# Will this change to a Trainium2 kernel pass its check?

The kernel runs 3 model parts in a row (granite350, mixerl, yuan) on the 8 cores of one Trainium2 chip. It is written with Tile and Bass and kept as a source tree under src/, which a build step joins into one file. The check builds it, runs it in the instruction-level simulator with the race detector on, and compares the outputs with a reference. The source before the change passes.

## The change

~~~diff
--- a/src/granite350/attention.py
+++ b/src/granite350/attention.py
@@ -9,10 +9,10 @@
 def run(S, nc, k):
     m, c, ar = k.g, k.consts, k.arena
     k.attn = st = State()
+    warm.keep(S, nc, k, 6, 8)
     for q, mark in enumerate(keys.turn(S, nc, k, 0, 4)):
         st.ready[q] = [mark]
     warm.keep(S, nc, k, 6, 6)
-    rotated = (S.pool, S.pool.mark(query.combine(nc.gpsimd, k, 1)))
     st.vx_ready = keys.values(S, nc, k)
     for t in scores.ORDER:
         scores.unit(S, nc, k, 0, t)
@@ -22,25 +22,30 @@
     for kv in range(4):
         units = [lambda t=t: scores.unit(S, nc, k, kv + 1, t) for t in scores.ORDER]
         if kv == 0:
-            between = units + nothing + [lambda: scores.rows(S, nc, k, 1)]
+            between = nothing + units + [lambda: (scores.rows(S, nc, k, 1), project(S, nc, k))]
         elif kv == 1:
-            between = [lambda: second(S, nc, k, rotated)] + units + [lambda: scores.rows(S, nc, k, 2)]
+            between = [lambda: turn(S, nc, k)] + units + [lambda: scores.rows(S, nc, k, 2)]
         elif kv == 2:
             between = units + nothing + [lambda: scores.rows(S, nc, k, 3)]
         else:
             between = nothing + [lambda: flip(S, nc, k, 0)] + 4 * nothing
         probs.head(S, nc, k, kv, between)
     nc.scalar.preload_act_table(ACT.Silu)
-    S.leave(S.pe, m.kall, m.kT, m.qT, m.mrow, m.vx, m.qr, m.mixN, c.ident, c.mask, c.maskT, c.zeros, *m.p)
+    S.leave(S.pe, m.hT, k.stream.tiles["w_q1"], m.kall, m.kT, m.qT, m.mrow, m.vx, m.qr, m.mixN, c.ident, c.mask, c.maskT, c.zeros, *m.p)
     S.leave(S.act, m.kT, m.qT, *m.p)
-    S.leave(S.dve, m.kT, m.qT, m.mrow, m.mixN, m.mixT, m.small)
+    S.leave(S.dve, m.kT, m.qT, m.mrow, m.mixN, m.mixT, m.small, m.rope_a, m.rope_b, k.cos, k.sin)
     S.leave(S.pool, m.qr, m.rope_a, m.rope_b)
-def second(S, nc, k, rotated):
+def project(S, nc, k):
+    st = k.attn
+    S.pe.wait(S.dve, st.max_done[6])
+    st.rotated = query.second(S, nc, k, 1)
+    st.bank1 = S.dve.n
+def turn(S, nc, k):
     st = k.attn
     S.pe.wait(S.dve, st.max_done[7])
     marks = keys.turn(S, nc, k, 1, 0)
-    marks += [query.turn(S, nc, k, kv, kv, rotated) for kv in (2, 3)]
-    st.ready[2] = st.ready[3] = marks
+    marks += [query.turn(S, nc, k, kv, kv, st.rotated) for kv in (2, 3)]
+    st.ready[2] = st.ready[3] = [*marks, (S.dve, st.bank1)]
 def flip(S, nc, k, kp):
     m, c, st = k.g, k.consts, k.attn
     S.pe.wait(S.dve, st.max_done[15])
--- a/src/granite350/mixout.py
+++ b/src/granite350/mixout.py
@@ -7,16 +7,16 @@
     m, c, ar, st = k.g, k.consts, k.arena, k.attn
     S.pe.wait(S.act, st.exp_done[19])
     done = []
-    for kp in range(2):
-        wo = k.stream.tiles[f"w_o{kp}"]
-        if kp:
+    for kp, n in ((0, 0), (1, None), (0, 1), (1, 0), (1, 1)):
+        if n is None:
             flip(S, nc, k, 1)
+            continue
         for mark in st.mix_ready[kp]:
             S.pe.wait(*mark)
-        for n in range(2):
-            for g in range(4):
-                last = nc.tensor.matmul(ar.bank(4 + n), lhsT=m.mixT[:, kp, g, :], rhs=wo[:, g, 512 * n : 512 * n + 512], start=kp + g == 0, stop=kp == 1 and g == 3)
-            done += [S.pe.mark(last)] * kp
+        wo = k.stream.tiles[f"w_o{kp}"]
+        for g in range(4):
+            last = nc.tensor.matmul(ar.bank(4 + n), lhsT=m.mixT[:, kp, g, :], rhs=wo[:, g, 512 * n : 512 * n + 512], start=kp + g == 0, stop=kp == 1 and g == 3)
+        done += [S.pe.mark(last)] * kp
     S.leave(S.pe, *[k.stream.tiles[f"w_o{n}"] for n in range(2)])
     rows, flips = [], []
     for n in range(2):
--- a/src/granite350/plan.py
+++ b/src/granite350/plan.py
@@ -46,8 +46,9 @@
     for q, n in enumerate(("w_k", "w_v")):
         kv.append((w[n].rearrange("(h p k) n -> p h (k n)", h=2, k=4), lambda t, q=q: t[:, q].rearrange("p (h k) n -> p h (k n)", h=2)))
     stream.add("wkv", [128, 2, 8, 256], kv)
-    for h in range(2):
-        stream.add(f"w_q{h}", [128, 4, 1024], [(rows("w_q", h), lambda t: t[:])])
+    for n in range(2):
+        parts = [(rows("w_q", h, slice(512 * n, 512 * n + 512)), lambda t, h=h: t[:, 4 * h : 4 * h + 4, :]) for h in range(2)]
+        stream.add(f"w_q{n}", [128, 8, 512], parts)
     wo = w["w_o"].rearrange("(kp kv g e) n -> kp kv e g n", kp=2, kv=2, g=4)
     for kp in range(2):
         stream.add(f"w_o{kp}", [128, 4, 1024], [(wo[kp, kv], lambda t, kv=kv: t[64 * kv : 64 * kv + 64]) for kv in range(2)])
--- a/src/granite350/query.py
+++ b/src/granite350/query.py
@@ -1,31 +1,28 @@
 from src.common import transpose, warm
+from src.common.matmul import accumulate
 from src.common.types import BF
 from src.granite350 import rope
-def project(S, nc, k):
+def first(S, nc, k):
     m, ar = k.g, k.arena
-    done = {}
-    for h in range(2):
-        wq = k.stream.tiles[f"w_q{h}"]
-        for i in range(4):
-            for n in range(2):
-                last = nc.tensor.matmul(ar.bank(n), lhsT=m.hT[:, 4 * h + i, :], rhs=wq[:, i, 512 * n : 512 * n + 512], start=h + i == 0, stop=h == 1 and i == 3)
-                if h == 1 and i == 3:
-                    done[n] = S.pe.mark(last)
-    warm.keep(S, nc, k, 5, 12)
-    S.dve.wait(S.pe, done[0])
-    S.dve.settle(products(nc, k, 0))
+    S.dve.wait(S.pe, project(S, nc, k, 0, 0))
+    warm.keep(S, nc, k, 5, 16)
+    S.dve.settle(products(nc, k, 0, 0))
     ready = (S.dve, S.dve.mark(combine(nc.vector, k, 0)))
     for kv in range(2):
         turn(S, nc, k, kv, 6 + kv, ready)
-    S.dve.wait(S.pe, done[1])
-    S.dve.mark(products(nc, k, 1))
-    k.consts.turn_rows(S, nc, ar.bank(4))
-    S.leave(S.pe, m.hT, m.qr, k.consts.ident, k.consts.zeros, ar.pairs[0], ar.pairs[2], ar.pairs[3], *[k.stream.tiles[f"w_q{n}"] for n in range(2)])
-    S.leave(S.dve, m.rope_a, m.rope_b, m.qr, m.qT, m.small, k.cos, k.sin, k.consts.cols, ar.pairs[0], ar.pairs[2], ar.pairs[3])
+    S.leave(S.pe, m.hT, m.qr, k.consts.ident, k.consts.zeros, ar.pairs[0], ar.pairs[2], ar.pairs[3], k.stream.tiles["w_q0"])
+    S.leave(S.dve, m.rope_a, m.rope_b, m.qr, m.qT, m.small, k.cos, k.sin, ar.pairs[0], ar.pairs[3])
     S.leave(S.act, m.qT, ar.pairs[3])
-def products(nc, k, n):
+def second(S, nc, k, bank):
+    S.dve.wait(S.pe, project(S, nc, k, 1, bank))
+    S.pool.wait(S.dve, S.dve.mark(products(nc, k, 1, bank)))
+    return S.pool, S.pool.mark(combine(nc.gpsimd, k, 1))
+def project(S, nc, k, n, bank):
+    wq = k.stream.tiles[f"w_q{n}"]
+    return accumulate(S, nc, k.arena.bank(bank), [(k.g.hT[:, i, :], wq[:, i, :]) for i in range(8)])
+def products(nc, k, n, bank):
     half = slice(512 * n, 512 * n + 512)
-    return rope.products(nc, k, k.arena.bank(n), k.g.rope_a[:, half], k.g.rope_b[:, half])
+    return rope.products(nc, k, k.arena.bank(bank), k.g.rope_a[:, half], k.g.rope_b[:, half])
 def combine(eng, k, n):
     half = slice(512 * n, 512 * n + 512)
     return rope.combine(eng, k.g.qr[:, half], k.g.rope_a[:, half], k.g.rope_b[:, half])
--- a/src/mixerl/channels.py
+++ b/src/mixerl/channels.py
@@ -6,11 +6,12 @@
 def norm(S, nc, k, tiles):
     m, c, ar = k.m, k.consts, k.arena
     stats = {j: m.small[:, 16 * j : 16 * j + 16] for j in tiles}
+    power = {}
     for j in tiles:
         S.pool.wait(S.dve, norms.mean_var(S, nc, m.x2full[:, :, j, :], stats[j]))
-    var = m.small[:, 16 * tiles[0] : 16 * tiles[-1] + 16].rearrange("p (j s) -> p j s", s=16)[:, :, 13]
-    S.dve.wait(S.pool, norms.rsqrt(S, nc, var, var, 1.0, C.EPS, c.half[:].broadcast_to((128, len(tiles)))))
+        power[j] = norms.rsqrt(S, nc, stats[j][:, 13:14], stats[j][:, 13:14], 1.0, C.EPS, c.half[:])
     for j in tiles:
+        S.dve.wait(S.pool, power[j])
         h = S.dve.mark(norms.apply(nc, m.hj[j][:].rearrange("p (c f) -> p c f", c=8), m.x2full[:, :, j, :], stats[j]))
         S.pe.wait(S.dve, h)
         out = ar.bank(NORM_BANKS[j]).bitcast(BF)
--- a/src/schedule.py
+++ b/src/schedule.py
@@ -57,23 +57,24 @@
         rows = (nc.sync, c.raw, k.sems["rows"], list(c.row_loads()))
         own = [(nc.sync, tile, k.sems[n], [(tile[:], src[:].unsqueeze(0).broadcast_to((128, 128)))]) for n, (tile, src) in k.rows.items()]
         cos, sin = (front.own_rows(k, n, t) for n, t in (("cos", k.cos), ("sin", k.sin)))
-        k.stream.batch(gains[0], front.own_rows(k, "x", g.x), "wkv", cos, sin, "w_q1", gains[1], rows, *own)
+        k.stream.batch(gains[0], front.own_rows(k, "x", g.x), "wkv", cos, sin, "w_q0")
         with k.beats.section("granite_front") as S:
             front.run(S, nc, k)
         ex.send(g.kall[:], g.kr[:], repeat="R (j i) f -> S (R i) j f", sizes={"i": 16})
         ex.send(g.vall[:], g.v[:], repeat="R (j i) f -> S (R i) j f", sizes={"i": 16})
         with k.beats.section("granite_query") as S:
-            query.project(S, nc, k)
-        k.stream.batch("y_in1", behind=(g.kall, g.vall))
+            query.first(S, nc, k)
+        k.stream.batch("w_q1", "w_o1", gains[1], rows, *own, "y_in0", behind=(g.kall, g.vall))
         with k.beats.section("granite_own") as S:
             attention.run(S, nc, k)
             mixout.run(S, nc, k)
             mlp.own(S, nc, k)
         ex.pair(g.xr[:], g.xo[:])
         k.stream.batch("y_in3")
-        fold(k, 0, 2, "pool")
         with k.beats.section("granite_other") as S:
             mlp.carry(k)
+            S.act.wait(S.dve, c.turn_rows(S, nc, k.arena.bank(3)))
+            yuan_fold.run(S, nc, k, (0, 1), S.pool, nc.gpsimd)
             mlp.hidden(S, nc, k, 1, lambda: yuan_fold.run(S, nc, k, (2, 3), S.dve, nc.vector))
             mlp.down(S, nc, k)
         ex.pair(g.got[:], g.part[:])
@@ -103,7 +104,7 @@
         with k.beats.section("mixer_second_up") as S:
             channels.second_up(S, nc, k)
         fold(k, 7, 8, "dve")
-        waiting(k, 6, 16)
+        waiting(k, 6, 40)
         with k.beats.section("mixer_output0") as S:
             output.run(S, nc, k, 0)
         ex.send(flat(m.y1[0]), m.y1o[0][:].rearrange("p j f -> p (j f)"), repeat="R p f -> S p R f")
~~~

## Review

The change moves query projection w_q1 into attention, moves turn_rows into granite_other, and reorders stream batches. In what order do the sections of src/schedule.py run, and which tiles do the batches load?

~~~text
$ cat -n src/schedule.py | sed -n '1,80p'
1	from contextlib import ExitStack
2	from types import SimpleNamespace
3	import concourse.bass as bass
4	from src.common.arena import CONST, RECV, Arena, Region
5	from src.common.consts import Consts
6	from src.common.exchange import Exchange
7	from src.common.section import Beats
8	from src.common.stream import Stream
9	from src.common import warm
10	from src.common.types import BF
11	from src.granite350 import attention, front, mixout, mlp, query
12	from src.granite350 import config as granite_config
13	from src.granite350 import plan as granite_plan
14	from src.mixerl import channels, hand, output, tokens
15	from src.mixerl import fold as mixer_fold
16	from src.mixerl import plan as mixer_plan
17	from src.yuan import fold as yuan_fold
18	from src.yuan import hidden
19	from src.yuan import norm as yuan_norm
20	from src.yuan import output as yuan_output
21	from src.yuan import plan as yuan_plan
22	def setup(tc, ins, stack):
23	    nc = tc.nc
24	    k = SimpleNamespace(nc=nc)
25	    k.arena = ar = Arena(nc, stack)
26	    k.w = {n.removeprefix("granite350_"): v for n, v in ins.items() if n.startswith("granite350_")}
27	    mw = {n.removeprefix("mixerl_"): v for n, v in ins.items() if n.startswith("mixerl_")}
28	    yw = {n.removeprefix("yuan_"): v for n, v in ins.items() if n.startswith("yuan_")}
29	    k.pid_sp, k.pid_pool = nc.sync.partition_id(), nc.gpsimd.partition_id()
30	    k.g, k.m, k.y = granite_plan.tensors(ar), mixer_plan.tensors(ar), yuan_plan.tensors(ar)
31	    region = Region(ar, CONST, RECV)
32	    k.consts = c = Consts(region, granite_config.BIG)
33	    k.cos, k.sin = region("cos", [128, 32], BF, 2), region("sin", [128, 32], BF, 2)
34	    k.g_t, k.b_t, k.b_dn = (region(n, [128, 128], BF, 2) for n in ("g_t", "b_t", "b_dn"))
35	    k.b_c16 = region("b_c16", [128, 8], BF, 2)
36	    k.rows = {"g_t": (k.g_t, mw["g_t0"]), "b_t": (k.b_t, mw["b_t0"]), "b_dn": (k.b_dn, mw["b_c0down"])}
37	    k.g_a, k.g_m = (c.gain(k.w[n], granite_plan.ORDER) for n in ("g_a", "g_m"))
38	    k.g_c, k.b_c = (c.gain(mw[n], "(p k) -> p k") for n in ("g_c0", "b_c0"))
39	    k.b_tu, k.b_td, k.b_up, k.g_y = (c.turned(v) for v in (mw["b_tu0"], mw["b_td0"], mw["b_c0up"], yw["g_m"]))
40	    k.ss1, k.r1, k.ss2, k.r2 = (k.g.small[:, i : i + 1] for i in range(4))
41	    k.stream = Stream(ar, tc)
42	    granite_plan.loads(k.stream, k.w)
43	    mixer_plan.loads(k.stream, mw)
44	    yuan_plan.loads(k.stream, yw)
45	    k.beats = Beats(tc)
46	    k.sems = {n: tc.alloc_semaphore(f"in_{n}") for n in ("x", "cos", "sin", "gains", "late", "rows", *k.rows)}
47	    return k
48	def run(tc, ins, outs):
49	    nc = tc.nc
50	    with ExitStack() as stack:
51	        k = setup(tc, ins, stack)
52	        g, m, y, c = k.g, k.m, k.y, k.consts
53	        buffers = [g.kall, g.vall, g.xr, g.got, m.xt, m.ht, m.x2full, *m.got, *m.y1, *y.got, y.y0, *y.y2]
54	        stack.enter_context(tc.manual_schedule())
55	        ex = Exchange(tc, stack, buffers, 16)
56	        gains = [(eng, c.gains[i], k.sems[n], list(c.gain_loads(2 * i, 2 * i + 2))) for i, (eng, n) in enumerate(((nc.scalar, "gains"), (nc.sync, "late")))]
57	        rows = (nc.sync, c.raw, k.sems["rows"], list(c.row_loads()))
58	        own = [(nc.sync, tile, k.sems[n], [(tile[:], src[:].unsqueeze(0).broadcast_to((128, 128)))]) for n, (tile, src) in k.rows.items()]
59	        cos, sin = (front.own_rows(k, n, t) for n, t in (("cos", k.cos), ("sin", k.sin)))
60	        k.stream.batch(gains[0], front.own_rows(k, "x", g.x), "wkv", cos, sin, "w_q1", gains[1], rows, *own)
61	        with k.beats.section("granite_front") as S:
62	            front.run(S, nc, k)
63	        ex.send(g.kall[:], g.kr[:], repeat="R (j i) f -> S (R i) j f", sizes={"i": 16})
64	        ex.send(g.vall[:], g.v[:], repeat="R (j i) f -> S (R i) j f", sizes={"i": 16})
65	        with k.beats.section("granite_query") as S:
66	            query.project(S, nc, k)
67	        k.stream.batch("y_in1", behind=(g.kall, g.vall))
68	        with k.beats.section("granite_own") as S:
69	            attention.run(S, nc, k)
70	            mixout.run(S, nc, k)
71	            mlp.own(S, nc, k)
72	        ex.pair(g.xr[:], g.xo[:])
73	        k.stream.batch("y_in3")
74	        fold(k, 0, 2, "pool")
75	        with k.beats.section("granite_other") as S:
76	            mlp.carry(k)
77	            mlp.hidden(S, nc, k, 1, lambda: yuan_fold.run(S, nc, k, (2, 3), S.dve, nc.vector))
78	            mlp.down(S, nc, k)
79	        ex.pair(g.got[:], g.part[:])
80	        k.stream.batch("y_in7")
~~~

How does src/common/stream.py, which src/schedule.py imports, allocate a tile, which queue does a batch use, and what do the behind argument and unnamed stream tiles mean?

~~~text
$ cat -n src/common/stream.py | sed -n '1,80p'
1	from src.common.arena import SLOT, SLOTS
2	from src.common.types import BF
3	RINGS = 16
4	class Stream:
5	    def __init__(self, arena, tc):
6	        self.tc, self.nc, self.arena, self.n, self.batches = tc, tc.nc, arena, 0, 0
7	        self.sems = [tc.alloc_semaphore(f"ring{i}") for i in range(RINGS)]
8	        self.plan, self.tiles = [], {}
9	    def add(self, name, shape, parts):
10	        self.plan.append((name, shape, parts))
11	    def batch(self, *items, behind=()):
12	        self.batches += 1
13	        done = {}
14	        with self.tc.tile_critical(name=f"stream{self.batches}", done=done):
15	            if behind:
16	                self.nc.sync.keepalive_nop([self.nc.sync.lower_ap(b[:]) for b in behind])
17	            for item in items:
18	                for eng, tile, sem, copies in self._upto(item) if isinstance(item, str) else [item]:
19	                    for out, src in copies:
20	                        eng.dma_start(out=out, in_=src).then_inc(sem, 16)
21	                    done.setdefault((sem, 16 * len(copies)), []).extend([tile[:], *(b[:] for b in behind)])
22	                    behind = ()
23	    def _upto(self, last):
24	        name = None
25	        while name != last:
26	            name, shape, parts = self.plan[self.n]
27	            tile = self.tiles[name] = self.arena.place(name, shape, BF, SLOT * (self.n % SLOTS))
28	            yield self.nc.sync, tile, self.sems[self.n % RINGS], [(part(tile), src) for src, part in parts]
29	            self.n += 1
~~~

src/common/stream.py places each tile at SLOT times (n modulo SLOTS), issues its DMAs on nc.sync and uses ring semaphore n modulo 16. What is the complete stream order in src/granite350/plan.py, and where do its tensors lie?

~~~text
$ cat -n src/granite350/plan.py | sed -n '1,75p'
1	from types import SimpleNamespace
2	from src.common.arena import RECV
3	from src.common.types import BF, F32
4	ORDER = "(h p k) -> p h k"
5	def tensors(ar):
6	    def at(cell, name, shape, dtype=BF, at=0):
7	        return ar.cell(cell, "g_" + name, shape, dtype, at)
8	    return SimpleNamespace(
9	        x=at("x", "x", [128, 1024]),
10	        y0=at("y0", "y0", [128, 1024]),
11	        hT=at("hT", "hT", [128, 8, 128]),
12	        rope_a=at("rope_a", "rope_a", [128, 1024], F32),
13	        rope_b=at("rope_b", "rope_b", [128, 1024], F32),
14	        kr=at("kr", "kr", [128, 256]),
15	        v=at("v", "v", [128, 256]),
16	        qr=at("qr", "qr", [128, 1024]),
17	        vx=at("vx", "vx", [128, 8, 4, 65]),
18	        kT=at("kT", "kT", [128, 4, 8, 128]),
19	        qT=at("qT", "qT", [128, 4, 8, 4, 16]),
20	        p=[at("p", f"p{i}", [128, 512], at=1024 * i) for i in range(4)],
21	        mixT=at("mixT", "mixT", [128, 2, 4, 128]),
22	        mixN=at("mixN", "mixN", [128, 2, 4, 2, 64]),
23	        small=at("small", "small", [128, 64], F32),
24	        mrow=at("small", "mrow", [128, 16], at=256),
25	        junk0=at("mixT", "junk0", [128, 1024]),
26	        x1=at("rope_a", "x1", [128, 1024], F32),
27	        hidT=at("rope_b", "hidT", [128, 4, 4, 128]),
28	        x1b=at("qr", "x1b", [128, 1024]),
29	        xs=at("xs", "xs", [128, 1024]),
30	        xo=at("xo", "xo", [128, 1026]),
31	        sg=[at("p", f"sg{i}", [128, 512], F32, 2048 * i) for i in range(2)],
32	        hid=[at("mixN", f"hid{i}", [128, 512], at=1024 * i) for i in range(2)],
33	        junk=at("qT", "junk", [128, 1024]),
34	        part=at("part", "part", [128, 1024]),
35	        xr=ar.place("g_xr", [128, 1026], BF, RECV + 36352),
36	        got=ar.place("g_got", [128, 1024], BF, RECV + 36352 + 2080),
37	        kall=ar.place("g_kall", [128, 8, 256], BF, RECV),
38	        vall=ar.place("g_vall", [128, 8, 256], BF, RECV + 4096),
39	    )
40	def tile(x, t):
41	    return x.rearrange("p (h c k) -> p h k c", h=2, k=4)[:, t // 4, t % 4, :]
42	def loads(stream, w):
43	    def rows(name, h, cols=slice(0, 1024)):
44	        return w[name].rearrange("(h p k) n -> p h k n", h=2, k=4)[:, h, :, cols]
45	    kv = []
46	    for q, n in enumerate(("w_k", "w_v")):
47	        kv.append((w[n].rearrange("(h p k) n -> p h (k n)", h=2, k=4), lambda t, q=q: t[:, q].rearrange("p (h k) n -> p h (k n)", h=2)))
48	    stream.add("wkv", [128, 2, 8, 256], kv)
49	    for h in range(2):
50	        stream.add(f"w_q{h}", [128, 4, 1024], [(rows("w_q", h), lambda t: t[:])])
51	    wo = w["w_o"].rearrange("(kp kv g e) n -> kp kv e g n", kp=2, kv=2, g=4)
52	    for kp in range(2):
53	        stream.add(f"w_o{kp}", [128, 4, 1024], [(wo[kp, kv], lambda t, kv=kv: t[64 * kv : 64 * kv + 64]) for kv in range(2)])
54	    for name in ("w_gate", "w_up"):
55	        for h in range(2):
56	            stream.add(f"{name}{h}", [128, 4, 1024], [(rows(name, h), lambda t: t[:])])
57	    down = w["w_down"].rearrange("(f p k) n -> f p k n", f=2, k=4)
58	    for f in range(2):
59	        stream.add(f"w_down{f}", [128, 4, 1024], [(down[f], lambda t: t[:])])
~~~

The stream places tiles in slots through arena.place. What are SLOT, SLOTS, CONST, RECV, bank, pairs and place in src/common/arena.py?

~~~text
$ cat -n src/common/arena.py | sed -n '1,80p'
1	from src.common.types import F32, U8
2	SLOT, SLOTS = 8192, 13
3	RING, CONST, RECV, WORK = 0, 106496, 110592, 163328
4	END = 212832
5	CELLS = dict(
6	    x=2048, y0=2048, hT=2048, rope_a=4096, rope_b=4096, kr=512, v=512, qr=2048, vx=4160, kT=8192, qT=4096, p=4096,
7	    mixT=2048, mixN=2048, small=512, small2=512, xs=2080, xo=2080, part=2048,
8	)
9	class Arena:
10	    def __init__(self, nc, stack):
11	        self.nc = nc
12	        self.base = -(-nc.sbuf_base // 32) * 32
13	        stack.enter_context(nc.sbuf_tensor("arena", [128, END], U8))
14	        at, self.cells = WORK, {}
15	        for name, size in CELLS.items():
16	            self.cells[name] = (at, at + size)
17	            at += size
18	        assert at <= END, at
19	        self.pairs = [nc.alloc_psum_tensor(f"pair{i}", [128, 1024], F32) for i in range(4)]
20	    def place(self, name, shape, dtype, offset):
21	        return self.nc.alloc_sbuf_tensor_at(name, list(shape), dtype, offset=self.base + offset)
22	    def cell(self, cell, name, shape, dtype, at=0, wide=False):
23	        a, b = self.cells[cell]
24	        size = 4 if dtype == F32 else 2
25	        for d in shape[1:]:
26	            size *= d
27	        assert wide or a + at + size <= b, (name, at, size)
28	        return self.place(name, shape, dtype, a + at)
29	    def bank(self, i):
30	        return self.pairs[i // 2][:, 512 * (i % 2) : 512 * (i % 2) + 512]
31	class Region:
32	    def __init__(self, arena, start, end):
33	        self.arena, self.at, self.end = arena, start, end
34	    def __call__(self, name, shape, dtype, size):
35	        n = size
36	        for d in shape[1:]:
37	            n *= d
38	        t = self.arena.place(name, shape, dtype, self.at)
39	        self.at += -(-n // 32) * 32
40	        assert self.at <= self.end, (name, self.at, self.end)
41	        return t
~~~

plan.py gives the slots wkv 0, w_q0 1, w_q1 2, w_o0 3 and w_o1 4, and the bank functions cover four pairs of two banks. The change renames second of attention.py to turn and adds project, which calls the new query.second. With which banks and waits do the unchanged lines of src/granite350/attention.py work?

~~~text
$ cat -n src/granite350/attention.py | sed -n '1,80p'
1	from src.common import transpose, warm
2	from src.common.types import ACT, BF
3	from src.granite350 import keys, probs, query, scores
4	class State:
5	    def __init__(self):
6	        self.ready, self.vx_ready, self.packs = {}, 0, 0
7	        self.max_done, self.rows_done, self.exp_done, self.values_done = {}, {}, {}, {}
8	        self.normed, self.bank_free, self.mix_ready = {}, {}, {}
9	def run(S, nc, k):
10	    m, c, ar = k.g, k.consts, k.arena
11	    k.attn = st = State()
12	    for q, mark in enumerate(keys.turn(S, nc, k, 0, 4)):
13	        st.ready[q] = [mark]
14	    warm.keep(S, nc, k, 6, 6)
15	    rotated = (S.pool, S.pool.mark(query.combine(nc.gpsimd, k, 1)))
16	    st.vx_ready = keys.values(S, nc, k)
17	    for t in scores.ORDER:
18	        scores.unit(S, nc, k, 0, t)
19	    S.pe.wait(*st.ready[1][0])
20	    scores.rows(S, nc, k, 0)
21	    nothing = [lambda: None]
22	    for kv in range(4):
23	        units = [lambda t=t: scores.unit(S, nc, k, kv + 1, t) for t in scores.ORDER]
24	        if kv == 0:
25	            between = units + nothing + [lambda: scores.rows(S, nc, k, 1)]
26	        elif kv == 1:
27	            between = [lambda: second(S, nc, k, rotated)] + units + [lambda: scores.rows(S, nc, k, 2)]
28	        elif kv == 2:
29	            between = units + nothing + [lambda: scores.rows(S, nc, k, 3)]
30	        else:
31	            between = nothing + [lambda: flip(S, nc, k, 0)] + 4 * nothing
32	        probs.head(S, nc, k, kv, between)
33	    nc.scalar.preload_act_table(ACT.Silu)
34	    S.leave(S.pe, m.kall, m.kT, m.qT, m.mrow, m.vx, m.qr, m.mixN, c.ident, c.mask, c.maskT, c.zeros, *m.p)
35	    S.leave(S.act, m.kT, m.qT, *m.p)
36	    S.leave(S.dve, m.kT, m.qT, m.mrow, m.mixN, m.mixT, m.small)
37	    S.leave(S.pool, m.qr, m.rope_a, m.rope_b)
38	def second(S, nc, k, rotated):
39	    st = k.attn
40	    S.pe.wait(S.dve, st.max_done[7])
41	    marks = keys.turn(S, nc, k, 1, 0)
42	    marks += [query.turn(S, nc, k, kv, kv, rotated) for kv in (2, 3)]
43	    st.ready[2] = st.ready[3] = marks
44	def flip(S, nc, k, kp):
45	    m, c, st = k.g, k.consts, k.attn
46	    S.pe.wait(S.dve, st.max_done[15])
47	    S.pe.wait(S.dve, st.normed[2 * kp + 1])
48	    marks = []
49	    for half, (line, copy) in enumerate(((S.act, nc.scalar.copy), (S.dve, nc.vector.tensor_copy))):
50	        bank = k.arena.bank(2 * kp + half).bitcast(BF)
51	        srcs = [m.mixN[:, kp, t].rearrange("p a e -> p (a e)") for t in (2 * half, 2 * half + 1)]
52	        line.wait(S.pe, transpose.blocks(S, nc, c.ident, [bank[:, 0:128], bank[:, 128:256]], srcs))
53	        src = bank[:, 0:256].rearrange("p (j g i) -> p g j i", j=4, g=4)
54	        out = m.mixT[:, kp].rearrange("p g (j i) -> p g j i", j=8)[:, :, 4 * half : 4 * half + 4, :]
55	        marks.append((line, line.mark(copy(out, src))))
56	    st.mix_ready[kp] = marks
~~~

Old second turned keys on bank 0 and queries on banks 2 and 3. Which banks and counts does src/granite350/probs.py use?

~~~text
$ cat -n src/granite350/probs.py | sed -n '1,70p'
1	from src.common.types import ACT, ALU
2	from src.granite350 import config as C
3	PACKS = ((0,), (1,), (2, 6), (3, 7), (4, 5))
4	def spans(pack):
5	    at = 0
6	    for b in pack:
7	        yield b, at, 4 - b // 2
8	        at += 128 * (4 - b // 2)
9	def head(S, nc, k, kv, between):
10	    st = k.attn
11	    S.pe.wait(S.act, st.rows_done[kv])
12	    for i, pack in enumerate(PACKS):
13	        between[i]()
14	        _scores(S, nc, k, kv, pack)
15	        if i:
16	            _values(S, nc, k, kv, i - 1)
17	    between[-1]()
18	    _values(S, nc, k, kv, len(PACKS) - 1)
19	    _normalize(S, nc, k, kv)
20	def _scores(S, nc, k, kv, pack):
21	    m, c, st = k.g, k.consts, k.attn
22	    q = st.packs
23	    bank = k.arena.bank(4 + q % 2)
24	    S.pe.wait(S.act, st.exp_done.get(q - 2, 0))
25	    for b, at, n in spans(pack):
26	        rhs = m.qT[:, kv, 2 * (b // 2) :].rearrange("p j g i -> p (j g i)")
27	        nc.tensor.matmul(bank[:, at : at + 128 * n], lhsT=m.kT[:, kv, b, :], rhs=rhs, start=True, stop=False)
28	        last = nc.tensor.matmul(bank[:, at : at + 128], lhsT=c.ident[:], rhs=c.maskT[:, b % 2, :], start=False, stop=True)
29	    S.act.wait(S.pe, S.pe.mark(last))
30	    S.act.wait(S.pe, st.values_done.get(q - 4, 0))
31	    st.exp_done[q] = S.act.mark(nc.scalar.activation(m.p[q % 4][:], bank, ACT.Exp, scale=C.SCORE_SCALE))
32	    st.packs += 1
33	def context(k, kv):
34	    return k.arena.bank(6 + kv % 2)[:, 0:260].rearrange("p (t e) -> p t e", t=4)
35	def _values(S, nc, k, kv, i):
36	    m, st = k.g, k.attn
37	    q = len(PACKS) * kv + i
38	    out = context(k, kv)
39	    S.pe.wait(S.pool, st.vx_ready)
40	    S.pe.wait(S.act, st.exp_done[q])
41	    for b, at, n in spans(PACKS[i]):
42	        for t in range(4 - n, 4):
43	            a = at + 128 * (t - 4 + n)
44	            first, end = b + t == 0, i == len(PACKS) - 1 and (b, t) == (5, 3)
45	            last = nc.tensor.matmul(out[:, t, :], lhsT=m.p[q % 4][:, a : a + 128], rhs=m.vx[:, b, kv, :], start=first, stop=end)
46	    st.values_done[q] = S.pe.mark(last)
47	def _normalize(S, nc, k, kv):
48	    m, st = k.g, k.attn
49	    out = context(k, kv)
50	    S.dve.wait(S.pe, st.values_done[len(PACKS) * kv + len(PACKS) - 1])
51	    inv = m.small[:, 48 + 4 * (kv % 2) : 52 + 4 * (kv % 2)]
52	    S.dve.settle(nc.vector.reciprocal(inv, out[:, :, 64]))
53	    mul = nc.vector.tensor_tensor(m.mixN[:, kv // 2, :, kv % 2, :], out[:, :, 0:64], inv.unsqueeze(2).broadcast_to((128, 4, 64)), op=ALU.mult)
54	    st.normed[kv] = S.dve.mark(mul)
55	    st.bank_free[kv + 2] = (S.dve, st.normed[kv])
~~~

attention.py calls scores.unit and scores.rows before the first head and, through the list between, inside the heads. Which banks do they write, and which marks guard each reuse of a bank in src/granite350/scores.py?

~~~text
$ cat -n src/granite350/scores.py | sed -n '1,50p'
1	from src.common.types import ALU, AX
2	ORDER = (3, 2, 1, 0)
3	def unit(S, nc, k, kv, t):
4	    m, c, st = k.g, k.consts, k.attn
5	    u, turn = 4 * kv + t, 4 * kv + ORDER.index(t)
6	    pair, n = k.arena.pairs[turn % 2], 256 * (t + 1)
7	    S.pe.wait(S.dve, st.max_done.get(turn - 2, 0))
8	    for mark in st.ready[kv]:
9	        S.pe.wait(*mark)
10	    lhsT = m.qT[:, kv, 2 * t : 2 * t + 2].rearrange("p j g i -> p (j g i)")
11	    keys = m.kT[:, kv].rearrange("p b t -> p (b t)")
12	    for a in range(0, n, 512):
13	        b = min(a + 512, n)
14	        nc.tensor.matmul(pair[:, a:b], lhsT=lhsT, rhs=keys[:, a:b], start=True, stop=b < n)
15	    diag = pair[:, 256 * t : n]
16	    last = nc.tensor.matmul(diag, lhsT=c.ident[:], rhs=c.mask[:].rearrange("p b t -> p (b t)"), start=False, stop=True)
17	    S.dve.wait(S.pe, S.pe.mark(last))
18	    inst = nc.vector.tensor_reduce(m.mrow[:, u : u + 1], pair[:, 0:n], axis=AX.X, op=ALU.max, negate=True)
19	    st.max_done[turn] = S.dve.mark(inst)
20	def rows(S, nc, k, kv):
21	    m, c, st = k.g, k.consts, k.attn
22	    out = k.arena.bank(6 + kv % 2)[0:1, :]
23	    S.pe.wait(*st.bank_free.get(kv, (S.dve, 0)))
24	    S.pe.wait(S.dve, st.max_done[4 * kv + 3])
25	    for t in range(4):
26	        u = 4 * kv + t
27	        last = nc.tensor.matmul(out[:, 128 * t : 128 * t + 128], lhsT=m.mrow[:, u : u + 1], rhs=c.ident[:], start=True, stop=True)
28	    S.act.wait(S.pe, S.pe.mark(last))
29	    st.rows_done[kv] = S.act.mark(nc.scalar.copy(m.qT[64:65, kv].rearrange("p j g i -> p (j g i)"), out))
~~~

The attention files show project on bank 1 guarded by max_done[6] and later units by the bank1 mark. turn_rows moves from the query section to granite_other. Which engines do the columns of turn_rows come from, and what does it return and release in src/common/consts.py?

~~~text
$ cat -n src/common/consts.py | sed -n '1,75p'
1	import concourse.bass as bass
2	from src.common.types import ALU, BF, F32
3	class Consts:
4	    def __init__(self, region, big):
5	        self.big = big
6	        self.ident = region("ident", [128, 128], BF, 2)
7	        self.ident32 = region("ident32", [128, 128], F32, 4)
8	        self.tri = region("tri", [128, 128], BF, 2)
9	        self.maskT = region("maskT", [128, 2, 128], BF, 2)
10	        self.mask = region("mask", [128, 2, 128], BF, 2)
11	        self.half = region("half", [128, 1], F32, 4)
12	        self.zeros = region("zeros", [128, 256], BF, 2)
13	        self.raw = region("raw", [32, 128], BF, 2)
14	        self.gains = [region(f"gains{i}", [128, 16], BF, 2) for i in range(2)]
15	        self.cols = region("cols", [128, 64], F32, 4)
16	        self.gain_parts, self.row_parts = [], []
17	    def gain(self, src, order):
18	        i = len(self.gain_parts)
19	        self.gain_parts.append((self.gains[i // 2][:, 8 * (i % 2) : 8 * (i % 2) + 8], src.rearrange(order, p=128, k=8 if "h" not in order else 4)))
20	        return self.cols[:, 8 * i : 8 * i + 8]
21	    def turned(self, src):
22	        at, n = sum(b - a for a, b, _ in self.row_parts), src.shape[0] // 128
23	        self.row_parts.append((at, at + n, src))
24	        return self.cols[:, 32 + at : 32 + at + n]
25	    def gain_loads(self, a, b):
26	        for dst, src in self.gain_parts[a:b]:
27	            yield dst.rearrange("p (h k) -> p h k", h=2) if len(src.shape) == 3 else dst, src
28	    def row_loads(self):
29	        for a, b, src in self.row_parts:
30	            yield self.raw[a:b, :], src.rearrange("(k p) -> k p", p=128)
31	    def build(self, S, nc, pid):
32	        p, g, big = S.pool, nc.gpsimd, self.big
33	        p.settle(g.memset(self.ident[:], 0.0))
34	        ident = p.mark(g.affine_select(out=self.ident[:], in_=self.ident[:], compare_op=ALU.not_equal, fill=1.0, base=0, pattern=[[-1, 128]], channel_multiplier=1))
35	        g.memset(self.half[:], -0.5)
36	        g.memset(self.maskT[:, 0, :], 0.0)
37	        p.settle(g.memset(self.tri[:], 0.0))
38	        g.memset(self.maskT[:, 1, :], big)
39	        p.settle(g.affine_select(out=self.tri[:], in_=self.tri[:], compare_op=ALU.is_ge, fill=big, base=0, pattern=[[1, 128]], channel_multiplier=-1))
40	        own = self.tri[:, bass.ds(pid * 16, 16)].unsqueeze(1).broadcast_to((128, 4, 16))
41	        for b in range(2):
42	            mask = g.tensor_copy(self.maskT[:, b, 64 * b : 64 * b + 64].rearrange("p (g i) -> p g i", g=4), own)
43	        return ident, p.settle(mask)
44	    def turn_masks(self, S, nc, bank, mask):
45	        out = bank.bitcast(BF)[:, 0:256]
46	        S.pe.wait(S.pool, mask)
47	        for b in range(2):
48	            last = nc.tensor.transpose(out[:, 128 * b : 128 * b + 128], self.maskT[:, b, :], self.ident[:])
49	        S.dve.wait(S.pe, S.pe.mark(last))
50	        return S.dve.mark(nc.vector.tensor_copy(self.mask[:].rearrange("p b t -> p (b t)"), out))
51	    def turn_rows(self, S, nc, bank):
52	        n = self.row_parts[-1][1]
53	        out = bank.bitcast(BF)[:, 0:n]
54	        S.dve.wait(S.pe, S.pe.mark(nc.tensor.transpose(out, self.raw[0:n, :], self.ident[0:n, 0:n])))
55	        nc.vector.tensor_copy(self.cols[:, 16:32], self.gains[1][:])
56	        done = S.dve.settle(nc.vector.tensor_copy(self.cols[:, 32 : 32 + n], out))
57	        S.leave(S.pe, self.raw)
58	        S.leave(S.dve, self.gains[1])
59	        return done
~~~

The fold of parts 0 and 1 moves from its own section into granite_other and bears on turned gains. On what does src/yuan/fold.py wait, which tiles does it scale, and what does it leave?

~~~text
$ cat -n src/yuan/fold.py | sed -n '1,50p'
1	from src.common.types import ACT, ALU
2	def run(S, nc, k, blocks, line, eng):
3	    for i in blocks:
4	        w = k.stream.tiles[f"y_in{i}"]
5	        second = w[:, 2:4, :].rearrange("p a n -> p (a n)")
6	        first = w[:, 0:2, :].rearrange("p a n -> p (a n)")
7	        last = nc.scalar.activation(second, second, ACT.Copy, scale=k.g_y[:, 8 + i : 9 + i])
8	        if line is S.pool:
9	            last = nc.scalar.activation(first, first, ACT.Copy, scale=k.g_y[:, i : i + 1])
10	        line.wait(S.act, S.act.mark(last))
11	        if line is S.pool:
12	            line.mark(eng.tensor_tensor(first, first, second, op=ALU.add))
13	        else:
14	            line.mark(eng.scalar_tensor_tensor(first, first, k.g_y[:, i : i + 1], second, op0=ALU.mult, op1=ALU.add))
15	        S.leave(S.act, w, k.consts.cols)
16	        S.leave(line, w)
17	        if line is S.dve:
18	            S.leave(line, k.consts.cols)
~~~

granite_other runs carry of src/granite350/mlp.py before the two added calls, and hidden and down after them. Which banks, engines and marks do these functions use, and does any of them touch bank 3 before the columns are copied?

~~~text
$ cat -n src/granite350/mlp.py | sed -n '1,80p'
1	from src.common import transpose
2	from src.common.matmul import accumulate
3	from src.common.types import ACT, ALU, BF
4	from src.granite350 import config as C
5	from src.granite350.mixout import factors
6	def own(S, nc, k):
7	    m, ar = k.g, k.arena
8	    k.hid_ready, k.hidT_ready, k.flip_done, k.silu_done = {}, {}, {}, {}
9	    S.act.wait(S.pool, k.r2_ready)
10	    S.dve.wait(S.pool, k.r2_ready)
11	    hidden(S, nc, k, 0, ready=k.x1T_ready)
12	    S.leave(S.pe, m.xs, *[k.stream.tiles[f"{w}{h}"] for w in ("w_gate", "w_up") for h in range(2)], *ar.pairs)
13	    S.leave(S.dve, m.small, *m.hid, *m.sg, *ar.pairs)
14	    S.leave(S.act, m.small, *m.sg, *ar.pairs)
15	def carry(k):
16	    k.hid_ready = dict.fromkeys(k.hid_ready, 0)
17	    k.silu_done = dict.fromkeys(k.silu_done, 0)
18	def hidden(S, nc, k, b, fill=None, ready=(0, 0)):
19	    m = k.g
20	    rows, factor = ((m.xs, k.r2), (m.xr, factors(m.xr)))[b]
21	    for q, name in enumerate(("w_gate", "w_up")):
22	        marks = _products(S, nc, k, b, q, name, rows[:, 0:1024].rearrange("p (k t) -> p k t", k=8), ready)
23	        if b:
24	            S.leave(S.pe, *[k.stream.tiles[f"{name}{h}"] for h in range(2)])
25	        for n in range(2):
26	            (_silu, _product)[q](S, nc, k, 2 * b + n, marks[n], factor)
27	        if (b, q) == (1, 0):
28	            flip(S, nc, k, 0)
29	            flip(S, nc, k, 1)
30	            fill()
31	def _products(S, nc, k, b, q, name, rows, ready):
32	    marks = []
33	    for h in range(2):
34	        w = k.stream.tiles[f"{name}{h}"]
35	        S.pe.wait(S.dve, ready[h])
36	        for n in range(2):
37	            out = k.arena.bank(4 * b + 2 * q + n)
38	            marks.append(accumulate(S, nc, out, [(rows[:, 4 * h + i, :], w[:, i, 512 * n : 512 * n + 512]) for i in range(4)], first=h == 0, last=h == 1))
39	    return marks[2:]
40	def _silu(S, nc, k, f, mark, factor):
41	    m = k.g
42	    S.act.wait(S.pe, mark)
43	    S.act.wait(S.dve, k.hid_ready.get(f - 2, 0))
44	    bank = k.arena.bank(4 * (f // 2) + f % 2)
45	    k.silu_done[f] = S.act.mark(nc.scalar.activation(m.sg[f % 2][:], bank, ACT.Silu, scale=factor))
46	def _product(S, nc, k, f, mark, factor):
47	    m = k.g
48	    S.dve.wait(S.pe, mark)
49	    S.dve.wait(S.act, k.silu_done[f])
50	    S.dve.wait(S.pe, k.flip_done.get(f - 2, 0))
51	    bank = k.arena.bank(4 * (f // 2) + 2 + f % 2)
52	    k.hid_ready[f] = S.dve.mark(nc.vector.scalar_tensor_tensor(m.hid[f % 2][:], bank, factor, m.sg[f % 2][:], op0=ALU.mult, op1=ALU.mult))
53	def flip(S, nc, k, f):
54	    m, c = k.g, k.consts
55	    out = k.arena.bank(f).bitcast(BF)
56	    S.pe.wait(S.dve, k.hid_ready[f])
57	    S.pe.wait(S.act, k.silu_done[f])
58	    units = m.hid[f % 2][:].rearrange("p (c i) -> p i c", i=4)
59	    k.flip_done[f] = transpose.blocks(S, nc, c.ident, [out[:, 128 * i : 128 * i + 128] for i in range(4)], [units[:, i, :] for i in range(4)])
60	    line, copy = ((S.act, nc.scalar.copy), (S.dve, nc.vector.tensor_copy))[f % 2]
61	    line.wait(S.pe, k.flip_done[f])
62	    k.hidT_ready[f] = (line, line.mark(copy(m.hidT[:, f].rearrange("p k t -> p (k t)"), out[:, 0:512])))
63	def _down(S, nc, k, b, n):
64	    m = k.g
65	    for f in range(2):
66	        w = k.stream.tiles[f"w_down{f}"]
67	        S.pe.wait(*k.hidT_ready[2 * b + f])
68	        pairs = [(m.hidT[:, 2 * b + f, i, :], w[:, i, 512 * n : 512 * n + 512]) for i in range(4)]
69	        mark = accumulate(S, nc, k.arena.bank(4 + 2 * b + n), pairs, first=f == 0, last=f == 1)
70	    return mark
71	def down(S, nc, k):
72	    m, ar = k.g, k.arena
73	    S.pe.wait(S.act, k.silu_done[3])
74	    own = _down(S, nc, k, 0, 0)
75	    flip(S, nc, k, 2)
76	    flip(S, nc, k, 3)
77	    S.dve.wait(S.pe, own)
78	    S.dve.mark(nc.vector.scalar_tensor_tensor(m.x1[:, 0:512], ar.bank(4), C.RESIDUAL, m.x1[:, 0:512], op0=ALU.mult, op1=ALU.add))
79	    for n, line in enumerate((S.act, S.dve)):
80	        half = slice(512 * n, 512 * n + 512)
~~~

The slots of y_in0 and y_in1 depend on the stream entries that come before them, and src/schedule.py adds the mixer's loads before Yuan's. Where do the mixer tensors lie, and which stream entries and readers of the turned columns appear in src/mixerl?

~~~text
$ grep -rnE '\.cell\(|at\("|at\('"'"'|\.place\(|RECV|stream\.add|region\(|\.(g_c|b_c|b_tu|b_td|b_up|g_y|g_t|b_t|b_dn)\b' src/mixerl
src/mixerl/tokens.py:4:    for vec, op in ((k.g_t, ALU.mult), (k.b_t, ALU.add)):
src/mixerl/tokens.py:15:        gelu.append(S.act.mark(nc.scalar.activation(m.gt[:, n, :], out, ACT.Gelu_apprx_tanh, bias=k.b_tu[:, n : n + 1])))
src/mixerl/tokens.py:25:        last = nc.vector.scalar_tensor_tensor(m.x2b[:, j, :], ar.bank(4 + j)[:, 0:128], k.b_td[:, j : j + 1], m.xt[:, j, :], op0=ALU.add, op1=ALU.add)
src/mixerl/tokens.py:29:        last = nc.vector.scalar_tensor_tensor(m.x2[:, j, :], ar.bank(4 + j)[:, 0:128], k.b_td[:, j : j + 1], m.xt[:, j, :], op0=ALU.add, op1=ALU.add)
src/mixerl/tokens.py:31:    S.dve.mark(nc.vector.tensor_tensor(m.x2[:], m.x2[:], k.b_dn[:].unsqueeze(1).broadcast_to((128, 3, 128)), op=ALU.add))
src/mixerl/tokens.py:34:    S.leave(S.dve, m.ht, m.xt, m.x2, k.consts.cols, k.g_t, k.b_t, k.b_dn, *ar.pairs[2:4])
src/mixerl/plan.py:2:from src.common.arena import RECV
src/mixerl/plan.py:6:        return ar.cell(cell, "m_" + name, shape, dtype, at, wide)
src/mixerl/plan.py:8:        return ar.place("m_" + name, shape, BF, RECV + at)
src/mixerl/plan.py:10:        hn=at("x", "hn", [128, 1024]),
src/mixerl/plan.py:11:        hj=[at("kT", f"hj{i}", [128, 1024], at=2048 * i) for i in range(3)],
src/mixerl/plan.py:12:        hT=at("qT", "hT", [128, 8, 384], wide=True),
src/mixerl/plan.py:13:        gc=at("vx", "gc", [128, 4, 384]),
src/mixerl/plan.py:14:        x2b=at("vx", "x2b", [128, 3, 128], at=3072),
src/mixerl/plan.py:15:        part=[at("rope_a", "part0", [128, 8, 2, 128]), at("hT", "part1", [128, 8, 1, 128])],
src/mixerl/plan.py:16:        gt=at("mixT", "gt", [128, 4, 128]),
src/mixerl/plan.py:17:        x2=at("part", "x2", [128, 3, 128], F32),
src/mixerl/plan.py:18:        y1o=[at("kr", "y1o0", [128, 2, 128]), at("v", "y1o1", [128, 1, 128])],
src/mixerl/plan.py:19:        small=at("small2", "small", [128, 64], F32),
src/mixerl/plan.py:20:        b_up=at("small2", "b_up", [128, 4], F32, 256),
src/mixerl/plan.py:32:    stream.add("m_tok", [128, 3072], tok)
src/mixerl/plan.py:33:    stream.add("m_up", [128, 8, 512], [(w["w_c0up"].rearrange("(p k) n -> p k n", p=128), lambda t: t[:])])
src/mixerl/plan.py:34:    stream.add("m_down", [128, 4, 1024], [(w["w_c0down"].rearrange("(k p) n -> p k n", p=128), lambda t: t[:])])
src/mixerl/channels.py:33:        k.gelu_done.append(S.act.mark(nc.scalar.activation(m.gc[:, n, cols], out, ACT.Gelu_apprx_tanh, bias=m.b_up[:, n : n + 1])))
src/mixerl/channels.py:56:    S.leave(S.act, m.hT, m.gc, m.b_up, m.part[0], *ar.pairs)
src/mixerl/channels.py:64:    S.leave(S.act, m.gc, m.b_up, *ar.pairs[0:2])
src/mixerl/fold.py:5:    bias = S.dve.mark(nc.vector.tensor_copy(k.b_c16[:], k.b_c))
src/mixerl/fold.py:12:    nc.vector.tensor_tensor(m.b_up[:], out, k.b_up, op=ALU.add)
src/mixerl/fold.py:14:        last = nc.vector.tensor_scalar(w[:, i, :], w[:, i, :], k.g_c[:, i : i + 1], None, op0=ALU.mult)
src/mixerl/fold.py:17:    S.leave(S.dve, w, k.b_c16, m.b_up, k.consts.cols, ar.pairs[3])
~~~

The mixer adds m_tok, m_up and m_down. Old fold was its own section and y_in1 was loaded before granite_own. At which ring slots do the Yuan entries lie, which tensors does src/yuan place, and who reads y_in0 and y_in1 after the fold?

~~~text
$ grep -rnE 'stream\.add|y_in|\.place\(|\.cell\(|RECV|at\("|g_y|cols' src/yuan
src/yuan/plan.py:2:from src.common.arena import RECV
src/yuan/plan.py:7:        return ar.cell(cell, "y_" + name, shape, dtype, at)
src/yuan/plan.py:9:        return ar.place("y_" + name, shape, BF, RECV + at)
src/yuan/plan.py:11:        yT=at("rope_b", "yT", [128, 8, 256]),
src/yuan/plan.py:12:        rt=at("qr", "rt", [128, 2, 128], F32),
src/yuan/plan.py:13:        rb=at("qr", "rb", [128, 256], F32, 1024),
src/yuan/plan.py:14:        junk=[at("xs", "junk0", [128, 1024]), at("xo", "junk1", [128, 1024])],
src/yuan/plan.py:15:        hid=at("vx", "hid", [128, 6, 256]),
src/yuan/plan.py:16:        tg=[at("mixT", f"tg{i}", [128, 256], F32, 1024 * i) for i in range(2)],
src/yuan/plan.py:17:        tu=[at("mixN", f"tu{i}", [128, 256], F32, 1024 * i) for i in range(2)],
src/yuan/plan.py:18:        sg=[at("x", f"sg{i}", [128, 256], F32, 1024 * i) for i in range(2)],
src/yuan/plan.py:19:        part=[at("kT", f"part{i}", [128, 2048], at=4096 * i) for i in range(2)],
src/yuan/plan.py:20:        res=at("hT", "res", [128, 2, 256]),
src/yuan/plan.py:21:        out=[at("kr", "out0", [128, 256]), at("v", "out1", [128, 256])],
src/yuan/plan.py:22:        small=at("small", "small", [128, 8], F32),
src/yuan/plan.py:34:        stream.add(f"y_in{i}", [128, 4, C.OWN], parts)
src/yuan/plan.py:40:        stream.add(f"y_down{i}", [128, 2, C.DIM], parts)
src/yuan/fold.py:4:        w = k.stream.tiles[f"y_in{i}"]
src/yuan/fold.py:7:        last = nc.scalar.activation(second, second, ACT.Copy, scale=k.g_y[:, 8 + i : 9 + i])
src/yuan/fold.py:9:            last = nc.scalar.activation(first, first, ACT.Copy, scale=k.g_y[:, i : i + 1])
src/yuan/fold.py:14:            line.mark(eng.scalar_tensor_tensor(first, first, k.g_y[:, i : i + 1], second, op0=ALU.mult, op1=ALU.add))
src/yuan/fold.py:15:        S.leave(S.act, w, k.consts.cols)
src/yuan/fold.py:18:            S.leave(line, k.consts.cols)
src/yuan/hidden.py:8:    w = [k.stream.tiles[f"y_in{i}"] for i in range(8)]
~~~

src/yuan/plan.py line 34 adds y_in entries and the mixer adds m_tok, m_up and m_down, so y_in0 is entry 14 in slot 1 and y_in1 is entry 15 in slot 2. Unread: the bodies of norms.py, waiting and the Yuan readers in full. Does the changed kernel pass the whole check?

## Verdict

1. The second query half moves into attention, turn_rows and fold 0-1 into granite_other, and loads are regrouped.
2. Bank 1: turn 4 (1024 columns, pair 0) is its last user before project; turn 6 waits max_done[4], project waits max_done[6]. Turn 8 waits ready[2], which now holds bank1. Banks 0, 2 and 3 stay guarded by max_done[7].
3. rope_a, rope_b, qr: Pool waits for products.
4. Ring: w_q1 lies in slot 2 and is left after project. y_in1 is entry 15, also slot 2, and is now loaded after granite_own. y_in0 takes slot 1, w_q0, left in the query section.
5. Queue: batch 2 waits for kall and vall, sent before the query section, so no cycle was found.
6. turn_rows, bank 3: flip(3) waits hid_ready[3], a later DVE mark. ACT waits for the columns; Pool waits for ACT; DVE settled them.
7. mixout: each n starts at kp 0 and stops at kp 1; flip(1) uses banks 2 and 3.
8. Norm: apply waits power[j], which follows mean_var.
9. The greatest risk is the late w_q1 read and its slot, closed by step 4. The body of waiting was not read; its longer count likely costs time only.

Forecast: passes.

## The check

~~~text
tile_stack_granite350_mixerl_yuan.py: 37 modules, 1280 lines
Relative error of output 0 in the simulator: 1.540e-03
Relative error of output 1 in the simulator: 3.783e-03
Relative error of output 2 in the simulator: 4.907e-03
1 passed
~~~

## What the pass rests on

The check printed 1 passed, with relative errors below 5e-03. The wait of Pool on DVE in the new second of query.py orders the rotation behind the late products. How do the lines of second now stand in src/granite350/query.py?

~~~text
$ cat -n src/granite350/query.py | sed -n '1,40p'
1	from src.common import transpose, warm
2	from src.common.matmul import accumulate
3	from src.common.types import BF
4	from src.granite350 import rope
5	def first(S, nc, k):
6	    m, ar = k.g, k.arena
7	    S.dve.wait(S.pe, project(S, nc, k, 0, 0))
8	    warm.keep(S, nc, k, 5, 16)
9	    S.dve.settle(products(nc, k, 0, 0))
10	    ready = (S.dve, S.dve.mark(combine(nc.vector, k, 0)))
11	    for kv in range(2):
12	        turn(S, nc, k, kv, 6 + kv, ready)
13	    S.leave(S.pe, m.hT, m.qr, k.consts.ident, k.consts.zeros, ar.pairs[0], ar.pairs[2], ar.pairs[3], k.stream.tiles["w_q0"])
14	    S.leave(S.dve, m.rope_a, m.rope_b, m.qr, m.qT, m.small, k.cos, k.sin, ar.pairs[0], ar.pairs[3])
15	    S.leave(S.act, m.qT, ar.pairs[3])
16	def second(S, nc, k, bank):
17	    S.dve.wait(S.pe, project(S, nc, k, 1, bank))
18	    S.pool.wait(S.dve, S.dve.mark(products(nc, k, 1, bank)))
19	    return S.pool, S.pool.mark(combine(nc.gpsimd, k, 1))
20	def project(S, nc, k, n, bank):
21	    wq = k.stream.tiles[f"w_q{n}"]
22	    return accumulate(S, nc, k.arena.bank(bank), [(k.g.hT[:, i, :], wq[:, i, :]) for i in range(8)])
23	def products(nc, k, n, bank):
24	    half = slice(512 * n, 512 * n + 512)
25	    return rope.products(nc, k, k.arena.bank(bank), k.g.rope_a[:, half], k.g.rope_b[:, half])
26	def combine(eng, k, n):
27	    half = slice(512 * n, 512 * n + 512)
28	    return rope.combine(eng, k.g.qr[:, half], k.g.rope_a[:, half], k.g.rope_b[:, half])
29	def turn(S, nc, k, kv, bank, ready):
30	    m, c = k.g, k.consts
31	    line, copy = ((S.act, nc.scalar.copy), (S.dve, nc.vector.tensor_copy))[kv % 2]
32	    bank = k.arena.bank(bank).bitcast(BF)
33	    S.pe.wait(*ready)
34	    srcs = [m.qr[:, 256 * kv + 64 * g : 256 * kv + 64 * g + 64] for g in range(4)]
35	    t = transpose.blocks(S, nc, c.ident, [bank[0:64, 128 * g : 128 * g + 128] for g in range(4)], srcs)
36	    line.wait(S.pe, t)
37	    src = bank[0:64, 0:512].rearrange("p (g j i) -> p g j i", g=4, i=16)
38	    return line, line.mark(copy(m.qT[0:64, kv].rearrange("p j g i -> p g j i"), src))
~~~

Line 18 of src/granite350/query.py makes Pool wait for the mark of the second products before line 19 rotates them, and PE waits on the mark of line 19 through turn. The patch keeps the DVE mark and takes only the Pool wait. Does the check catch the rotation that then has no order behind the products?

The wait of Pool on the DVE mark in query.py line 18 guards the second halves of rope_a and rope_b. The old products finished in the query section, so Tile ordered them before Pool at the edge; now both lie in granite_own, where Tile adds no wait between body instructions. Without the wait, Pool runs combine once vx is copied, likely long before w_q1 is multiplied, and reads columns 512 to 1023 of rope_a and rope_b, which the front and the first half do not write. The kernel should fail at that read as unwritten bytes.

~~~diff
--- a/src/granite350/query.py
+++ b/src/granite350/query.py
@@ -15,7 +15,7 @@
     S.leave(S.act, m.qT, ar.pairs[3])
 def second(S, nc, k, bank):
     S.dve.wait(S.pe, project(S, nc, k, 1, bank))
-    S.pool.wait(S.dve, S.dve.mark(products(nc, k, 1, bank)))
+    S.dve.mark(products(nc, k, 1, bank))
     return S.pool, S.pool.mark(combine(nc.gpsimd, k, 1))
 def project(S, nc, k, n, bank):
     wq = k.stream.tiles[f"w_q{n}"]
~~~

Bad read: the build should pass, then the run should stop at the Pool subtraction of combine in granite_own, with a message on uninitialized bytes of g_rope_a or g_rope_b, likely before the race detector names a RaceCondition.

~~~text
tile_stack_granite350_mixerl_yuan.py: 37 modules, 1280 lines
E   concourse.bass_interp.WorkerFailure: Worker process crashed during simulation: 2 (exit code 1), 3 (exit code 1), 4 (exit code 1), 5 (exit code 1), 6 (exit code 1), 7 (exit code 1), 8 (exit code 1)
E   Worker 2 raised RuntimeError: Attempt to read data for sbuf tensor timed_kernel/g_rope_a_101 (id: 10) accessed memory that's uninitialized [len(self.mem_ids) = 128]
E   caused by RuntimeError: in instruction I-581: OpDebugInfo(OpDebugInfoData { op_name: None, tensorizer_id: None, filename: Some("tile_stack_granite350_mixerl_yuan.py"), lineno: Some(327), bass_funcname: Some("granite350_rope__combine"), kernel_name: Some("test_tile_stack_granite350_mixerl_yuan:timed_kernel"), 
E   (The other workers' errors are in this exception's `raised`, and on stderr.)
1 failed
~~~

## Why

In the changed src/granite350/query.py, second makes S.pool wait for the S.dve mark of the second-half products, so combine on nc.gpsimd reads columns 512 to 1023 of rope_a and rope_b after they are written. With only that wait removed and the mark kept, Worker 2 stopped in granite350_rope__combine on uninitialized bytes of g_rope_a; with the wait the changed kernel passed. These runs do not isolate the bank1 mark in st.ready, the later load of y_in1 or the turn_rows wait in src/schedule.py.

In these runs the rotation of the second query half held where its products came in the earlier granite_query section, whose S.leave for S.dve names rope_a and rope_b, or where Pool waited for their mark inside granite_own, and failed where both stood in granite_own without that wait.

Read before the verdict: src/schedule.py:1-80, src/common/stream.py:1-80, src/granite350/plan.py:1-75, src/common/arena.py:1-80, src/granite350/attention.py:1-80, src/granite350/probs.py:1-70, src/granite350/scores.py:1-50, src/common/consts.py:1-75, src/yuan/fold.py:1-50, src/granite350/mlp.py:1-80.
